# Will this change to a Trainium2 kernel pass its check?

The kernel runs 3 model parts in a row (siglip, confl, internlm) on the 8 cores of one Trainium2 chip. It is written with Tile and Bass and kept as a source tree under src/, which a build step joins into one file. The check builds it, runs it in the instruction-level simulator with the race detector on, and compares the outputs with a reference. The source before the change passes.

## The change

~~~diff
--- a/src/common/attention.py
+++ b/src/common/attention.py
@@ -8,6 +8,7 @@
 def score(nc, a, s, n, i, q, k):
     if n + i > 1:
         nc.tensor.wait_ge(s.at_e, n + i - 1)
+        warm(nc, a, 1, i % 2)
     nc.tensor.matmul(a.f32(i % 2), q(i % 2, i // 2), k(i % 2), start=True, stop=True).then_inc(s.at_s, 1)
 def peak(nc, a, s, n, i):
     nc.vector.wait_ge(s.at_s, n + i + 1)
--- a/src/schedule.py
+++ b/src/schedule.py
@@ -71,16 +71,16 @@
     siglip.start(nc, a, s, stream, S("b_q"), finish)
     siglip.mixes(nc, a, s, stream)
     table(nc, a, ACT.Gelu_apprx_tanh, 0)
-    for h in range(2):
-        siglip.collect(nc, a, s, stream, h)
-        siglip.settle(nc, a, s, h)
-        own.launch(nc, a, s, h, 0, 288)
+    siglip.collect(nc, a, s, stream, 0)
+    siglip.settle(nc, a, s, 0)
+    own.launch(nc, a, s, 0, 0, 288)
     nc.tensor.wait_ge(s.at_x, 4)
     tables.norms(nc, a, s, stream)
     nc.vector.wait_ge(s.tab_act, 7)
     nc.tensor.wait_ge(s.tab_act, 7)
+    siglip.collect(nc, a, s, stream, 1)
     up_bias = a["vecS"][:, vs.col["b_up"] : vs.col["b_up"] + 4], S("b_up_t")
-    siglip.up(nc, a, s, stream, 0, up_bias, {})
+    siglip.up(nc, a, s, stream, 0, up_bias, {0: lambda: siglip.settle(nc, a, s, 1), 1: lambda: own.launch(nc, a, s, 1, 0, 288)})
     vectors.columns(nc, a, vt, a["rowT"], a.f32(4, 15), (s.vec_in3, 16), s.vec_pe)
     vectors.keep(nc, a.f32(4, 15), a["taps"][:, :], (s.vec_pe, 3), s.vec_dve)
     vectors.keep(nc, a["colC"][:, 0 : vc.w], a["vecC"][:, 0 : vc.w], (s.vec_in2, 16 * len(vc.loads)), s.vec_dve)
@@ -136,8 +136,7 @@
         got(h, 4, "b_pw2", 1.0)
         go(h, 4, 3)
         out(h, 4)
-    for c in range(5, 8):
-        key(c)
+        key(6 - h)
     up2 = lambda j, h, hooks: ff.up(nc, a, s, stream, h, "f2", 18 + 4 * j, 5, C("b_f2up"), cplan.F2UP, hooks)
     down2 = lambda j, h, hooks, later=None: ff.down(nc, a, s, stream, h, "f2", 18 + 4 * j, (48 + 4 * j, 34 + 4 * j, 14), cplan.F2DOWN, hooks, later)
     up2(0, 1, {})
@@ -156,6 +155,7 @@
     nc.gpsimd.wait_ge(s.gat[1], 96)
     for send in rest:
         send()
+    key(7)
 def tail(nc, a, s, stream, full):
     got = lambda: chain.collect(nc, a, s, 0, 5, cplan.ROW["b_f2down"][1], 0.5, stream.at(cplan.B_F2))
     outputs.send(nc, s, full[1], a["y1_1"][:, :], 1, s.yout1)
~~~

## Review

The diff alters three places: the score function in attention.py, the siglip loop in schedule.py, and the placement of key calls. This look asks what schedule.py holds around the second hunk of the diff: which instructions stand between collect, settle, launch and up.

~~~text
$ cat -n src/schedule.py | sed -n '40,116p'
40	    entry.residual_load(nc, a, s, ins, nc.gpsimd.partition_id())
41	    nc.tensor.wait_ge(s.col_act, 1)
42	    vectors.columns(nc, a, vs, a["rowS"], ps, loaded, s.vec_pe, slice(18, None))
43	def later_loads(nc, a, s, stream, ins):
44	    nc.sync.wait_ge(s.v_pe, 4)
45	    iplan.values(nc, a, stream, ins, 0)
46	    nc.sync.wait_ge(s.vec_pe, 3)
47	    for h in range(2):
48	        nc.sync.wait_ge(s.gat[h], 16)
49	        nc.sync.wait_ge(s.up_pe, 5 * h + 1)
50	        iplan.keys(nc, a, stream, ins, range(4 + 2 * h, 6 + 2 * h))
51	    nc.sync.wait_ge(s.gat[1], 48)
52	    iplan.weights(nc, a, stream, ins)
53	    iplan.last(nc, a, stream, ins)
54	    iplan.values(nc, a, stream, ins, 2)
55	    iplan.values(nc, a, stream, ins, 3)
56	    nc.sync.wait_ge(s.dn_pe, 40)
57	    nc.sync.wait_ge(s.conv, 16)
58	    iplan.values(nc, a, stream, ins, 1)
59	def blocks(nc, a, s, stream, vs, vc, vt, full):
60	    S, C = (lambda n: a["vecS"][:, vs.col[n] :]), (lambda n: a["vecC"][:, vc.col[n] :])
61	    C1 = lambda n: C(n)[:, 0:1]
62	    key = lambda c: keys.chunk(nc, a, s, stream, c, (4, 7))
63	    got = lambda h, k, row, factor: chain.collect(nc, a, s, h, k, cplan.ROW[row][1], factor, stream.at(cplan.ROW[row][0]))
64	    take = lambda h: chain.handover(nc, a, s, h, 1, 288, stream.at(splan.BD))
65	    go = lambda h, k, n: chain.settle(nc, a, s, h, k, n)
66	    out = lambda h, k: own.launch(nc, a, s, h, k, 256)
67	    def finish():
68	        vectors.keep(nc, a.f32(7, vs.w), a["vecS"][:, 0 : vs.w], (s.vec_pe, 2), s.vec_dve)
69	        for eng in (nc.scalar, nc.vector, nc.tensor):
70	            eng.wait_ge(s.vec_dve, 1)
71	    siglip.start(nc, a, s, stream, S("b_q"), finish)
72	    siglip.mixes(nc, a, s, stream)
73	    table(nc, a, ACT.Gelu_apprx_tanh, 0)
74	    for h in range(2):
75	        siglip.collect(nc, a, s, stream, h)
76	        siglip.settle(nc, a, s, h)
77	        own.launch(nc, a, s, h, 0, 288)
78	    nc.tensor.wait_ge(s.at_x, 4)
79	    tables.norms(nc, a, s, stream)
80	    nc.vector.wait_ge(s.tab_act, 7)
81	    nc.tensor.wait_ge(s.tab_act, 7)
82	    up_bias = a["vecS"][:, vs.col["b_up"] : vs.col["b_up"] + 4], S("b_up_t")
83	    siglip.up(nc, a, s, stream, 0, up_bias, {})
84	    vectors.columns(nc, a, vt, a["rowT"], a.f32(4, 15), (s.vec_in3, 16), s.vec_pe)
85	    vectors.keep(nc, a.f32(4, 15), a["taps"][:, :], (s.vec_pe, 3), s.vec_dve)
86	    vectors.keep(nc, a["colC"][:, 0 : vc.w], a["vecC"][:, 0 : vc.w], (s.vec_in2, 16 * len(vc.loads)), s.vec_dve)
87	    for eng in (nc.scalar, nc.vector):
88	        eng.wait_ge(s.vec_dve, 3)
89	    tables.expand(nc, a, s, stream, a["taps"])
90	    siglip.down(nc, a, s, stream, 0, {})
91	    siglip.up(nc, a, s, stream, 1, up_bias, {2: lambda: take(0), 4: lambda: go(0, 1, 0)})
92	    siglip.down(nc, a, s, stream, 1, {1: lambda: out(0, 1)})
93	    table(nc, a, ACT.Silu, 1)
94	    tables.turn(nc, a, s)
95	    up1 = lambda h, hooks: ff.up(nc, a, s, stream, h, "f1", 10 + 4 * h, 2, C("b_f1up"), cplan.F1UP, hooks)
96	    down1 = lambda h, hooks: ff.down(nc, a, s, stream, h, "f1", 10 + 4 * h, (24 + 4 * h, 18 + 4 * h, 6), cplan.F1DOWN, hooks)
97	    up1(0, {2: lambda: take(1), 3: lambda: go(1, 1, 0)})
98	    down1(0, {0: lambda: out(1, 1)})
99	    nc.tensor.wait_ge(s.tab_dve, 3)
100	    key(0)
101	    up1(1, {1: lambda: got(0, 2, "b_f1down", 0.5), 2: lambda: go(0, 2, 1), 3: lambda: out(0, 2)})
102	    down1(1, {})
103	    cqkv.project(nc, a, s, stream, 0, 3, (26, 6), C1, {1: lambda: got(1, 2, "b_f1down", 0.5), 2: lambda: go(1, 2, 1)})
104	    out(1, 2)
105	    cqkv.rotate(nc, a, s, 0)
106	    cqkv.project(nc, a, s, stream, 1, 3, (26, 6), C1)
107	    table(nc, a, ACT.Exp, 2)
108	    cqkv.rotate(nc, a, s, 1)
109	    for h in range(2):
110	        outputs.send(nc, s, full[0], a[f"y0_{h}"][:, :], h, s.yout0)
111	    attn.run(nc, a, s, stream, 8, 4, (32, 26, 6))
112	    table(nc, a, ACT.Sigmoid, 3)
113	    for h in range(2):
114	        got(h, 3, "b_o", 1.0)
115	        go(h, 3, 2)
116	        out(h, 3)
~~~

Lines 74 to 83 show collect, settle and launch for both halves before the at_x wait and tables.norms. This look asks where functions such as collect, settle, launch, up and score are defined, and where calls of warm and key and the semaphores at_x and at_e occur.

~~~text
$ grep -rnE 'def (warm|collect|settle|launch|up|norms|chunk|mixes|handover|score)\b|warm\(|at_x|at_e\b|siglip =|import .*siglip|keys\.chunk|[^a-z]key\(' src
src/schedule.py:14:from src.siglip import layer as siglip
src/schedule.py:62:    key = lambda c: keys.chunk(nc, a, s, stream, c, (4, 7))
src/schedule.py:78:    nc.tensor.wait_ge(s.at_x, 4)
src/schedule.py:100:    key(0)
src/schedule.py:117:    key(1)
src/schedule.py:121:    key(2)
src/schedule.py:129:        keys.chunk(nc, a, s, stream, c, (2, 3))
src/schedule.py:140:        key(c)
src/internlm/mix.py:34:def collect(nc, a, s, arrived):
src/internlm/spread.py:27:def launch(nc, a, s):
src/internlm/keys.py:3:def chunk(nc, a, s, stream, c, banks):
src/common/warm.py:1:def warm(nc, a, n, bank):
src/common/mlp.py:5:def up(nc, a, s, h, n, K, w, sizes, func, bias, arrived, loaded, hooks):
src/common/own.py:49:def launch(nc, a, s, h, k, W):
src/common/attention.py:8:def score(nc, a, s, n, i, q, k):
src/common/attention.py:10:        nc.tensor.wait_ge(s.at_e, n + i - 1)
src/common/attention.py:20:    nc.scalar.activation(a["P"][:, i % 3, :], a.f32(i % 2), ACT.Exp, bias=sm[:, 0:1], accum_out=sm[:, 1:2]).then_inc(s.at_e, 1)
src/common/attention.py:23:    v.wait_ge(s.at_e, n + i + 1)
src/common/attention.py:52:    nc.vector.tensor_scalar(mix(i % 2, i // 4), region(a, i, dh, rows), bias(i % 2), None, ALU.add).then_inc(s.at_x, 1)
src/common/attention.py:59:    warm(nc, a, 12, PV[0][0])
src/common/sems.py:2:at_s at_m at_e at_p at_t at_c at_v at_x
src/confl/ff.py:5:def up(nc, a, s, stream, h, f, n, arrived, bias, load, hooks):
src/confl/chain.py:4:def collect(nc, a, s, h, k, row, factor, *loaded):
src/confl/chain.py:7:def handover(nc, a, s, h, k, Ws, *loaded):
src/confl/chain.py:22:def settle(nc, a, s, h, k, n):
src/confl/tables.py:33:def norms(nc, a, s, stream):
src/confl/attn.py:16:        mlp.down(nc, a, s, h, before, D, lhs, [128], a["cw_o"], [(s.at_x, outs + 2 * h + 2)], stream.at(plan.WO), True, {})
src/siglip/layer.py:27:def mixes(nc, a, s, stream):
src/siglip/layer.py:49:    ready = [(s.at_x, 2 * h + 1), (s.at_x, 2 * h + 2)]
src/siglip/layer.py:51:def settle(nc, a, s, h):
src/siglip/layer.py:54:def up(nc, a, s, stream, h, bias, hooks):
src/siglip/layer.py:63:def collect(nc, a, s, stream, h):
~~~

Lines 74 to 83 leave the third hunk unseen: key calls move relative to the conv section. This look asks what stands between line 112 and the tail function in schedule.py.

~~~text
$ cat -n src/schedule.py | sed -n '112,172p'
112	    table(nc, a, ACT.Sigmoid, 3)
113	    for h in range(2):
114	        got(h, 3, "b_o", 1.0)
115	        go(h, 3, 2)
116	        out(h, 3)
117	    key(1)
118	    nc.tensor.wait_ge(s.dn_act, 30)
119	    nc.tensor.wait_ge(s.dn_dve, 10)
120	    conv.glu(nc, a, s, stream, 0, 4, C1)
121	    key(2)
122	    conv.glu(nc, a, s, stream, 1, 4, C1)
123	    table(nc, a, ACT.Silu, 4)
124	    nc.tensor.wait_ge(s.kt_act, 6)
125	    iqkv.fold(nc, a, s, stream, C("ilm_g0"), 0)
126	    conv.taps(nc, a, s)
127	    iqkv.fold(nc, a, s, stream, C("ilm_g1"), 1)
128	    for c in (3, 4):
129	        keys.chunk(nc, a, s, stream, c, (2, 3))
130	    conv.norm(nc, a, s, C1)
131	    nc.tensor.wait_ge(s.kt_act, 10)
132	    for j, h in enumerate((1, 0)):
133	        conv.project(nc, a, s, stream, h, (40 + 4 * j, 30 + 2 * j, 10 + 2 * j), {})
134	    nc.tensor.wait_ge(s.cv_dve, 4)
135	    for h in (1, 0):
136	        got(h, 4, "b_pw2", 1.0)
137	        go(h, 4, 3)
138	        out(h, 4)
139	    for c in range(5, 8):
140	        key(c)
141	    up2 = lambda j, h, hooks: ff.up(nc, a, s, stream, h, "f2", 18 + 4 * j, 5, C("b_f2up"), cplan.F2UP, hooks)
142	    down2 = lambda j, h, hooks, later=None: ff.down(nc, a, s, stream, h, "f2", 18 + 4 * j, (48 + 4 * j, 34 + 4 * j, 14), cplan.F2DOWN, hooks, later)
143	    up2(0, 1, {})
144	    down2(0, 1, {})
145	    up2(1, 0, {3: lambda: got(1, 5, "b_f2down", 0.5)})
146	    def last_norm():
147	        own.average(nc, a, s, 1, 5)
148	        chain.final(nc, a, s, 1, 5)
149	        spread.square(nc, a, s)
150	    def last_spread():
151	        spread.average(nc, a, s, 11)
152	        spread.normalize(nc, a, s)
153	    rest = []
154	    down2(1, 0, {0: last_norm, 2: last_spread}, rest)
155	    spread.launch(nc, a, s)
156	    nc.gpsimd.wait_ge(s.gat[1], 96)
157	    for send in rest:
158	        send()
159	def tail(nc, a, s, stream, full):
160	    got = lambda: chain.collect(nc, a, s, 0, 5, cplan.ROW["b_f2down"][1], 0.5, stream.at(cplan.B_F2))
161	    outputs.send(nc, s, full[1], a["y1_1"][:, :], 1, s.yout1)
162	    iqkv.project(nc, a, s, 6, got)
163	    table(nc, a, ACT.Exp, 5)
164	    own.average(nc, a, s, 0, 5)
165	    iqkv.rotate(nc, a, s, stream)
166	    chain.final(nc, a, s, 0, 5)
167	    nc.gpsimd.wait_ge(s.y_dve, 4)
168	    outputs.send(nc, s, full[1], a["y1_0"][:, :], 0, s.yout1)
169	    scores.cached(nc, a, s)
170	    scores.softmax(nc, a, s)
171	def run(tc, ins, outs):
172	    nc = tc.nc
~~~

The grep listed src/internlm/keys.py:3 as the definition behind the moved key calls, and lines 135 to 140 put key(5) to key(7) after both halves, while the change puts key(7) after line 158. This look asks which banks, counts and engines chunk uses.

~~~text
$ cat -n src/internlm/keys.py | sed -n '1,30p'
1	from src.internlm import plan
2	GROUP = 8
3	def chunk(nc, a, s, stream, c, banks):
4	    t = nc.tensor
5	    t.wait_ge(*stream.at(plan.KEYS + c + c // 4))
6	    for i in range(2):
7	        ps, n = a.b16(banks[i]), 2 * c + i
8	        if n > 1:
9	            t.wait_ge(s.kt_act, n - 1)
10	        for b in range(GROUP):
11	            x = t.transpose(ps[:, b * 128 : b * 128 + 128], a["kTc"][:, GROUP * n + b, :], a["ident"][:, :])
12	        x.then_inc(s.kt_pe, 1)
13	        nc.scalar.wait_ge(s.kt_pe, n + 1)
14	        nc.scalar.copy(a["kTc"][:, GROUP * n : GROUP * n + GROUP, :].rearrange("p b s -> p (b s)"), ps).then_inc(s.kt_act, 1)
~~~

The grep put score and the warm call at src/common/attention.py, where the first hunk adds a warm into bank i % 2. This look asks who reads bank i % 2, what the at_e and at_m counts mean there, and where at_x is raised.

~~~text
$ cat -n src/common/attention.py | sed -n '1,75p'
1	from concourse import mybir
2	from src.common.warm import warm
3	ALU = mybir.AluOpType
4	ACT = mybir.ActivationFunctionType
5	AX = mybir.AxisListType
6	COMBOS = 8
7	PV = ((2, 3), (4, 7))
8	def score(nc, a, s, n, i, q, k):
9	    if n + i > 1:
10	        nc.tensor.wait_ge(s.at_e, n + i - 1)
11	    nc.tensor.matmul(a.f32(i % 2), q(i % 2, i // 2), k(i % 2), start=True, stop=True).then_inc(s.at_s, 1)
12	def peak(nc, a, s, n, i):
13	    nc.vector.wait_ge(s.at_s, n + i + 1)
14	    nc.vector.tensor_reduce(a["sm"][:, i % 4, 0:1], a.f32(i % 2), AX.X, ALU.max, negate=True).then_inc(s.at_m, 1)
15	def power(nc, a, s, n, i):
16	    sm = a["sm"][:, i % 4, :]
17	    nc.scalar.wait_ge(s.at_m, n + i + 1)
18	    if n + i > 2:
19	        nc.scalar.wait_ge(s.at_t, n + i - 2)
20	    nc.scalar.activation(a["P"][:, i % 3, :], a.f32(i % 2), ACT.Exp, bias=sm[:, 0:1], accum_out=sm[:, 1:2]).then_inc(s.at_e, 1)
21	def scale(nc, a, s, n, i):
22	    v, sm, P = nc.vector, a["sm"][:, i % 4, :], a["P"][:, i % 3, :]
23	    v.wait_ge(s.at_e, n + i + 1)
24	    v.reciprocal(sm[:, 2:3], sm[:, 1:2])
25	    v.drain()
26	    v.tensor_scalar(P, P, sm[:, 2:3], None, ALU.mult).then_inc(s.at_p, 1)
27	def turn(nc, a, s, n, i):
28	    t, P, ps = nc.tensor, a["P"][:, i % 3, :], a.f32(5 + i % 2)
29	    t.wait_ge(s.at_p, n + i + 1)
30	    if n + i > 1:
31	        t.wait_ge(s.at_c, n + i - 1)
32	    for c in range(4):
33	        x = t.matmul(ps[:, c * 128 : c * 128 + 128], P[:, c * 128 : c * 128 + 128], a["ident"][:, :], start=True, stop=True, skip_group_check=True)
34	    x.then_inc(s.at_t, 1)
35	def keep(nc, a, s, n, i):
36	    nc.scalar.wait_ge(s.at_t, n + i + 1)
37	    if n + i > 1:
38	        nc.scalar.wait_ge(s.at_v, n + i - 1)
39	    nc.scalar.copy(a["PT"][:, i % 2, :], a.f32(5 + i % 2)).then_inc(s.at_c, 1)
40	def region(a, i, dh, rows):
41	    lo = rows * (i % 2)
42	    return a.bank[PV[i // 4][i % 2]][lo : lo + dh, 0:256]
43	def weigh(nc, a, s, n, i, v, dh, rows):
44	    nc.tensor.wait_ge(s.at_c, n + i + 1)
45	    c0 = (i // 2 % 2) * 128
46	    po = region(a, i, dh, rows)[:, c0 : c0 + 128]
47	    for c in range(4):
48	        x = nc.tensor.matmul(po, v(c, i % 2), a["PT"][:, i % 2, c * 128 : c * 128 + 128], start=c == 0, stop=c == 3, skip_group_check=True)
49	    x.then_inc(s.at_v, 1)
50	def out(nc, a, s, n, i, mix, bias, dh, rows):
51	    nc.vector.wait_ge(s.at_v, n + i + 1)
52	    nc.vector.tensor_scalar(mix(i % 2, i // 4), region(a, i, dh, rows), bias(i % 2), None, ALU.add).then_inc(s.at_x, 1)
53	def run(nc, a, s, n, q, k, v, mix, bias, dh, rows):
54	    score(nc, a, s, n, 0, q, k)
55	    peak(nc, a, s, n, 0)
56	    power(nc, a, s, n, 0)
57	    score(nc, a, s, n, 1, q, k)
58	    peak(nc, a, s, n, 1)
59	    warm(nc, a, 12, PV[0][0])
60	    for i in range(COMBOS + 1):
61	        if i < COMBOS:
62	            if i + 1 < COMBOS:
63	                power(nc, a, s, n, i + 1)
64	            scale(nc, a, s, n, i)
65	            if i + 2 < COMBOS:
66	                score(nc, a, s, n, i + 2, q, k)
67	                peak(nc, a, s, n, i + 2)
68	            turn(nc, a, s, n, i)
69	            keep(nc, a, s, n, i)
70	        if i:
71	            weigh(nc, a, s, n, i - 1, v, dh, rows)
72	            if (i - 1) % 4 > 1:
73	                out(nc, a, s, n, i - 1, mix, bias, dh, rows)
~~~

The grep placed siglip's mixes, settle, up and collect in src/siglip/layer.py lines 27 to 63. This look asks what collect, settle and up use, since the second hunk moves half 1's collect past tables.norms and the tab_act waits, and its settle into up.

~~~text
$ cat -n src/siglip/layer.py | sed -n '1,75p'
1	from concourse import mybir
2	from src.common import attention, exchange, mlp, own, vectors
3	from src.siglip import entry, plan, qkv
4	from src.siglip.config import D, DH, EPS, FF, K, W
5	ACT = mybir.ActivationFunctionType
6	def start(nc, a, s, stream, rows, finish):
7	    for pair in range(2):
8	        for j in range(2):
9	            entry.statistics(nc, a, 2 * pair + j, stream.at(plan.X0 + 2 * pair + j))
10	        entry.normalize(nc, a, s, pair)
11	        if pair == 0:
12	            qkv.scale(nc, a, s, stream, 0)
13	        for j in range(2):
14	            entry.turn(nc, a, s, 2 * pair + j)
15	            entry.keep(nc, a, s, 2 * pair + j)
16	        if pair == 0:
17	            qkv.scale_k(nc, a, s, stream)
18	            finish()
19	        else:
20	            qkv.scale(nc, a, s, stream, 2)
21	        qkv.keys(nc, a, s, pair)
22	    qkv.fold(nc, a, s, stream)
23	    qkv.biases(nc, a, s, rows)
24	    qkv.keep(nc, a, s)
25	    qkv.values(nc, a, s)
26	    entry.residual(nc, a, s)
27	def mixes(nc, a, s, stream):
28	    q = lambda hd, t: a["qT"][0:DH, hd, t * 128 : t * 128 + 128]
29	    k = lambda hd: a["kT"][0:DH, hd, :]
30	    v = lambda c, hd: a["V"][:, c, hd * DH : hd * DH + DH]
31	    mix = lambda hd, h: a["mixT"][0:DH, hd, h * 256 : h * 256 + 256]
32	    bias = lambda hd: a["qkvb"][0:DH, 4 + hd : 5 + hd]
33	    for sem in (s.qk_dve, s.qk_act, s.v_act, s.v_dve):
34	        nc.tensor.wait_ge(sem, 2)
35	    nc.gpsimd.wait_ge(s.v_pe, 4)
36	    nc.gpsimd.wait_ge(s.res_pe, 2)
37	    exchange.credit(nc, s, s.free, *(a[n][:] for n in ("recv0", "recv1", "hall0", "hall1")))
38	    nc.gpsimd.wait_ge(s.free, exchange.ARRIVE)
39	    nc.vector.wait_ge(s.res_act, 2)
40	    nc.tensor.wait_ge(s.res_act, 2)
41	    vectors.spread(nc, a, (4, 7), a["brow"][:, 2:4, :], a["normS"], (stream.at(plan.GM), stream.at(plan.BM)), (s.tab_pe, 0), (s.tab_act, 0))
42	    nc.tensor.wait_ge(s.tab_act, 2)
43	    nc.vector.wait_ge(s.tab_act, 2)
44	    attention.run(nc, a, s, 0, q, k, v, mix, bias, DH, 0)
45	    for h in range(2):
46	        project(nc, a, s, stream, h)
47	def project(nc, a, s, stream, h):
48	    lhs = lambda m, u: a["mixT"][0:DH, m, h * 256 + u * 128 : h * 256 + u * 128 + 128]
49	    ready = [(s.at_x, 2 * h + 1), (s.at_x, 2 * h + 2)]
50	    mlp.down(nc, a, s, h, (6 * h, 3 * h, 3 * h), D, lhs, [DH, DH], a["sw_o"], ready, stream.at(plan.WO), True, {})
51	def settle(nc, a, s, h):
52	    own.average(nc, a, s, h, 0)
53	    own.normalize(nc, a, s, h, 0, W, EPS, a["normS"][:, 0, :], a["normS"][:, 1, :])
54	def up(nc, a, s, stream, h, bias, hooks):
55	    cols = a["sw_up"][:, :, 0:512].rearrange("p c (q m) -> p c m q", m=4)
56	    w = lambda c, m: cols[:, c, m, :] if m < 4 else a["sw_up"][:, c, 512:538]
57	    mlp.up(nc, a, s, h, 5 * h, K, w, FF, ACT.Gelu_apprx_tanh, lambda m: bias[0][:, m : m + 1] if m < 4 else bias[1][:, 0:1], 1, stream.at(plan.UP), hooks)
58	def down(nc, a, s, stream, h, hooks):
59	    lhs = lambda m, u: a[f"hid{h}"][0 : FF[m], m, u * 128 : u * 128 + 128]
60	    ready = [(s.up_act, 5 * h + m + 1) for m in range(5)]
61	    nc.tensor.wait_ge(*stream.at(plan.DOWN_T))
62	    mlp.down(nc, a, s, h, (12 + 6 * h, 6 + 6 * h, 6), D, lhs, FF, a["sw_down"], ready, stream.at(plan.DOWN), False, hooks)
63	def collect(nc, a, s, stream, h):
64	    own.total(nc, a, s, h, 0, W, a["brow"][:, 0, 0:W], stream.at(plan.BO))
65	    own.update(nc, a, s, h, 0, W)
~~~

The grep showed that the moved key calls run through keys.chunk, and the listing of schedule.py that line 124 waits on kt_act. This look asks which lines of src wait on or raise the kt counts, the gat counts and tab_act, since the moves may change their order.

~~~text
$ grep -rnE 'kt_[a-z]+|s\.gat|tab_act|tab_pe|up_pe|own_|vec_pe' src
src/schedule.py:36:    vectors.columns(nc, a, vs, a["rowS"], ps, loaded, s.vec_pe, slice(0, 18))
src/schedule.py:37:    nc.scalar.wait_ge(s.vec_pe, 1)
src/schedule.py:42:    vectors.columns(nc, a, vs, a["rowS"], ps, loaded, s.vec_pe, slice(18, None))
src/schedule.py:46:    nc.sync.wait_ge(s.vec_pe, 3)
src/schedule.py:48:        nc.sync.wait_ge(s.gat[h], 16)
src/schedule.py:49:        nc.sync.wait_ge(s.up_pe, 5 * h + 1)
src/schedule.py:51:    nc.sync.wait_ge(s.gat[1], 48)
src/schedule.py:68:        vectors.keep(nc, a.f32(7, vs.w), a["vecS"][:, 0 : vs.w], (s.vec_pe, 2), s.vec_dve)
src/schedule.py:80:    nc.vector.wait_ge(s.tab_act, 7)
src/schedule.py:81:    nc.tensor.wait_ge(s.tab_act, 7)
src/schedule.py:84:    vectors.columns(nc, a, vt, a["rowT"], a.f32(4, 15), (s.vec_in3, 16), s.vec_pe)
src/schedule.py:85:    vectors.keep(nc, a.f32(4, 15), a["taps"][:, :], (s.vec_pe, 3), s.vec_dve)
src/schedule.py:124:    nc.tensor.wait_ge(s.kt_act, 6)
src/schedule.py:131:    nc.tensor.wait_ge(s.kt_act, 10)
src/schedule.py:156:    nc.gpsimd.wait_ge(s.gat[1], 96)
src/schedule.py:184:        for sem, n in ((s.gat[1], 96), (s.y_dve, 3), (s.yout0, 16 * 8), (s.il_dve, 1), (s.dn_act, 42), (s.dn_dve, 14), (s.up_act, 26), *(stream.at(iplan.ISIN + c) for c in range(4))):
src/internlm/spread.py:14:def average(nc, a, s, own_done):
src/internlm/spread.py:16:    nc.tensor.wait_ge(s.own_dve[1], own_done)
src/internlm/spread.py:29:    exchange.gather(nc, s, a["hall1"][:, :, 0:256], a["hsend1"][:, 0:256], s.gat[1])
src/internlm/scores.py:10:    t.wait_ge(s.kt_act, 16)
src/internlm/qkv.py:18:    v.wait_ge(s.gat[1], ARRIVE * arrived)
src/internlm/qkv.py:19:    nc.scalar.wait_ge(s.gat[1], ARRIVE * arrived)
src/internlm/keys.py:9:            t.wait_ge(s.kt_act, n - 1)
src/internlm/keys.py:12:        x.then_inc(s.kt_pe, 1)
src/internlm/keys.py:13:        nc.scalar.wait_ge(s.kt_pe, n + 1)
src/internlm/keys.py:14:        nc.scalar.copy(a["kTc"][:, GROUP * n : GROUP * n + GROUP, :].rearrange("p b s -> p (b s)"), ps).then_inc(s.kt_act, 1)
src/common/mlp.py:7:    t.wait_ge(s.gat[h], ARRIVE * arrived)
src/common/mlp.py:15:        i.then_inc(s.up_pe, 1)
src/common/mlp.py:16:        nc.scalar.wait_ge(s.up_pe, n + m + 1)
src/common/own.py:9:    t.wait_ge(s.own_dve[h], 2 * k)
src/common/own.py:17:    i.then_inc(s.own_pe[h], 1)
src/common/own.py:20:    v.wait_ge(s.own_pe[h], 2 * k + 1)
src/common/own.py:30:    v.scalar_tensor_tensor(mv[:, 1:2], mv[:, 0:1], mv[:, 0:1], mv[:, 1:2], ALU.mult, ALU.add).then_inc(s.own_dve[h], 1)
src/common/own.py:32:    nc.tensor.wait_ge(s.own_dve[h], 2 * k + 1)
src/common/own.py:33:    nc.tensor.matmul(a.f32(BANK + h, 2), a["gsum"][:, :], a["mv"][:, h, :], start=True, stop=True).then_inc(s.own_pe[h], 1)
src/common/own.py:36:    v.wait_ge(s.own_pe[h], 2 * k + 2)
src/common/own.py:48:    v.transpose(a[f"hsend{h}"][:, 0:W].rearrange("p (c t) -> p c t", c=K), xn.rearrange("p (q c) -> p c q", c=K)).then_inc(s.own_dve[h], 1)
src/common/own.py:50:    nc.gpsimd.wait_ge(s.own_dve[h], 2 * k + 2)
src/common/own.py:51:    exchange.gather(nc, s, a[f"hall{h}"][:, :, 0:W], a[f"hsend{h}"][:, 0:W], s.gat[h])
src/common/own.py:52:    nc.gpsimd.wait_ge(s.gat[h], ARRIVE * (k + 1))
(55 lines in all)
~~~

Layer.py lines 51 to 65 route collect and settle to own.total, own.update, own.average and own.normalize; in keys.py the tensor engine waits for kt_act before it writes a bank (line 9, for n > 1), and the scalar engine waits for kt_pe before it reads it (line 13). The hazards so far are shared banks, counts of own_dve and a gat wait. Which banks and counts does own.py use?

~~~text
$ cat -n src/common/own.py | sed -n '1,60p'
1	from concourse import mybir
2	from src.common import exchange
3	from src.common.exchange import ARRIVE
4	from src.common.rsqrt import rsqrt
5	ALU = mybir.AluOpType
6	BANK = 5
7	def total(nc, a, s, h, k, W, bias, *loaded):
8	    t, ps, recv, sel = nc.tensor, a.f32(BANK + h, W), a[f"recv{h}"], a["sel"]
9	    t.wait_ge(s.own_dve[h], 2 * k)
10	    for load in loaded:
11	        t.wait_ge(*load)
12	    t.matmul(ps[:, :], a["selg"][:, :], bias, start=True, stop=False, skip_group_check=True)
13	    for u in range(2):
14	        t.wait_ge(s.sct[h][u], ARRIVE * (k + 1))
15	        for g in range(4):
16	            i = t.matmul(ps[32 * g : 32 * g + 32, :], sel[:, u, :], recv[:, u, g * W : g * W + W], start=False, stop=u == 1, skip_group_check=True)
17	    i.then_inc(s.own_pe[h], 1)
18	def update(nc, a, s, h, k, W, factor=1.0):
19	    v, x = nc.vector, a["xown"][:, h, 0:W]
20	    v.wait_ge(s.own_pe[h], 2 * k + 1)
21	    v.scalar_tensor_tensor(x, a.f32(BANK + h, W), factor, x, ALU.mult, ALU.add)
22	    v.drain()
23	    rows(nc, a, s, h, W)
24	def rows(nc, a, s, h, W):
25	    v, st, mv = nc.vector, a["st"][:, h, :], a["mv"][:, h, :]
26	    v.bn_stats(st, a["xown"][:, h, 0:W])
27	    v.drain()
28	    v.bn_aggr(mv, st)
29	    v.drain()
30	    v.scalar_tensor_tensor(mv[:, 1:2], mv[:, 0:1], mv[:, 0:1], mv[:, 1:2], ALU.mult, ALU.add).then_inc(s.own_dve[h], 1)
31	def average(nc, a, s, h, k):
32	    nc.tensor.wait_ge(s.own_dve[h], 2 * k + 1)
33	    nc.tensor.matmul(a.f32(BANK + h, 2), a["gsum"][:, :], a["mv"][:, h, :], start=True, stop=True).then_inc(s.own_pe[h], 1)
34	def moments(nc, a, s, h, k, eps):
35	    v, ps, tot = nc.vector, a.f32(BANK + h, 2), a["tot"][:, h, :]
36	    v.wait_ge(s.own_pe[h], 2 * k + 2)
37	    v.tensor_scalar(tot[:, 1:2], ps[:, 1:2], eps, None, ALU.add)
38	    v.drain()
39	    v.scalar_tensor_tensor(tot[:, 2:3], ps[:, 0:1], ps[:, 0:1], tot[:, 1:2], ALU.mult, ALU.subtract)
40	    return ps[:, 0:1], rsqrt(v, tot[:, 2:3], a["nw"][:, h, :, 0:1])
41	def normalize(nc, a, s, h, k, W, eps, gain, bias):
42	    v, xn, tmp, K = nc.vector, a[f"xn{h}"][:, 0:W], a[f"tmp{h}"][:, 0:W], W // 32
43	    mean, r = moments(nc, a, s, h, k, eps)
44	    v.scalar_tensor_tensor(tmp, a["xown"][:, h, 0:W], mean, gain, ALU.subtract, ALU.mult)
45	    v.drain()
46	    v.scalar_tensor_tensor(xn, tmp, r, bias, ALU.mult, ALU.add)
47	    v.drain()
48	    v.transpose(a[f"hsend{h}"][:, 0:W].rearrange("p (c t) -> p c t", c=K), xn.rearrange("p (q c) -> p c q", c=K)).then_inc(s.own_dve[h], 1)
49	def launch(nc, a, s, h, k, W):
50	    nc.gpsimd.wait_ge(s.own_dve[h], 2 * k + 2)
51	    exchange.gather(nc, s, a[f"hall{h}"][:, :, 0:W], a[f"hsend{h}"][:, 0:W], s.gat[h])
52	    nc.gpsimd.wait_ge(s.gat[h], ARRIVE * (k + 1))
~~~

The grep put the tensor gat wait at src/common/mlp.py line 7 and up_pe at line 15. The hooks 0 and 1 in the second hunk run inside up. This look asks which banks up and down write, what they wait for, and where hooks run.

~~~text
$ cat -n src/common/mlp.py | sed -n '1,60p'
1	from concourse import mybir
2	from src.common import exchange, tokens
3	from src.common.exchange import ARRIVE
4	ACT = mybir.ActivationFunctionType
5	def up(nc, a, s, h, n, K, w, sizes, func, bias, arrived, loaded, hooks):
6	    t, hall, hid = nc.tensor, a[f"hall{h}"], a[f"hid{h}"]
7	    t.wait_ge(s.gat[h], ARRIVE * arrived)
8	    t.wait_ge(*loaded)
9	    for m, rows in enumerate(sizes):
10	        ps = a.f32((n + m) % 2, 256)
11	        if n + m > 1:
12	            t.wait_ge(s.up_act, n + m - 1)
13	        for c in range(K):
14	            i = t.matmul(ps[0:rows, :], w(c, m), tokens.half(hall, c), start=c == 0, stop=c == K - 1)
15	        i.then_inc(s.up_pe, 1)
16	        nc.scalar.wait_ge(s.up_pe, n + m + 1)
17	        nc.scalar.activation(hid[0:rows, m, :], ps[0:rows, :], func, bias=bias(m)[0:rows, 0:1]).then_inc(s.up_act, 1)
18	        hooks.get(m, lambda: None)()
19	def pieces(D):
20	    return [(u, lo, min(512, D - lo)) for u in range(2) for lo in range(0, D, 512)]
21	def down(nc, a, s, h, n, D, lhs, sizes, w, ready, loaded, both, hooks, later=None):
22	    t, part, count = nc.tensor, a[f"part{h}"], len(pieces(D)) // 2
23	    t.wait_ge(*loaded)
24	    t.wait_ge(s.dn_act, n[1])
25	    t.wait_ge(s.dn_dve, n[2])
26	    for q, (u, lo, cols) in enumerate(pieces(D)):
27	        ps, dve = a.f32(2 + q % 2, cols), both and q % 2
28	        if q > 1:
29	            t.wait_ge(*((s.dn_dve, n[2] + q // 2) if dve else (s.dn_act, n[1] + (q // 2 if both else q - 1))))
30	        for m, rows in enumerate(sizes):
31	            if q == 0 or (u == 1 and lo == 0):
32	                t.wait_ge(*ready[m] if q == 0 else ready[-1])
33	            i = t.matmul(ps, lhs(m, u), w[0:rows, m, lo : lo + cols], start=m == 0, stop=m == len(sizes) - 1)
34	        i.then_inc(s.dn_pe, 1)
35	        eng = nc.vector if dve else nc.scalar
36	        eng.wait_ge(s.dn_pe, n[0] + q + 1)
37	        out = part[:, u, lo : lo + cols]
38	        (eng.tensor_copy(out, ps) if dve else eng.copy(out, ps)).then_inc(s.dn_dve if dve else s.dn_act, 1)
39	        hooks.get(q, lambda: None)()
40	        if q % count == count - 1:
41	            u and hooks.get("last", lambda: None)()
42	            copies = n[1] + (q // 2 if both else q) + 1, n[2] + ((q + 1) // 2 if both else 0)
43	            send = lambda u=u, copies=copies: scatter(nc, a, s, h, u, D, copies)
44	            send() if later is None else later.append(send)
45	def scatter(nc, a, s, h, u, D, copies):
46	    nc.gpsimd.wait_ge(s.dn_act, copies[0])
47	    nc.gpsimd.wait_ge(s.dn_dve, copies[1])
48	    exchange.scatter(nc, s, a[f"recv{h}"][:, u : u + 1, 0:D], a[f"part{h}"][:, u : u + 1, 0:D], s.sct[h][u])
~~~

Own.py lines 6 to 8 and 33 use bank 5 + h, so half 1 lies in bank 6; mlp.py lines 10 and 27 use banks 0 to 3. On the hazard of shared banks: which other lines place data in banks, above all 4 and 7 for key(7) and 6 for half 1, and what does warm write?

~~~text
$ grep -rnE 'a\.b16\(|bank\[|a\.f32\((4|5|6|7|b|k|n\b|ps|BANK\))|nc\.tensor\.matmul\(a\.|ps = a\.f32\(|def warm|nc\.tensor\.matmul\(.*bank|spread\(nc, a,' src
src/schedule.py:35:    ps, loaded = a.f32(7, vs.w), (s.vec_in, 16 * len(vs.loads))
src/schedule.py:68:        vectors.keep(nc, a.f32(7, vs.w), a["vecS"][:, 0 : vs.w], (s.vec_pe, 2), s.vec_dve)
src/schedule.py:84:    vectors.columns(nc, a, vt, a["rowT"], a.f32(4, 15), (s.vec_in3, 16), s.vec_pe)
src/schedule.py:85:    vectors.keep(nc, a.f32(4, 15), a["taps"][:, :], (s.vec_pe, 3), s.vec_dve)
src/internlm/mix.py:6:    t, ps = nc.tensor, a.f32(5, 256)
src/internlm/mix.py:24:            x = t.matmul(a.f32(bank), a["mixI"][:, g * 128 : g * 128 + 128], a["iw_o"][:, g, n * 512 : n * 512 + 512], start=g == 0, stop=g == 1)
src/internlm/mix.py:28:        (eng.tensor_copy if n % 2 else eng.copy)(part[:, n * 512 : n * 512 + 512], a.f32(bank)).then_inc(sem, 1)
src/internlm/mix.py:35:    t, ps, recv = nc.tensor, a.f32(6, 256), flat(a["recv0"])
src/internlm/spread.py:17:    nc.tensor.matmul(a.f32(BANK, 1), a["gsum"][:, :], a["mv"][:, 1, 0:1], start=True, stop=True).then_inc(s.il_pe, 1)
src/internlm/scores.py:44:    pt = a.b16(4, 256)
src/internlm/qkv.py:50:    pt = a.b16(1, 256)
src/internlm/keys.py:7:        ps, n = a.b16(banks[i]), 2 * c + i
src/common/warm.py:1:def warm(nc, a, n, bank):
src/common/warm.py:4:        nc.tensor.matmul(a.f32(bank), a["ident"][:, :], zeros, start=True, stop=True, skip_group_check=True)
src/common/arena.py:21:        return [self.t[n][(slice(None),) * len(self.t[n].shape)] for n in names] + [self.bank[b][:, :] for b in banks]
src/common/arena.py:25:        return self.bank[i][:, 0:n]
src/common/arena.py:27:        return self.bank[i][:, :].bitcast(BF16)[:, 0:n]
src/common/mlp.py:10:        ps = a.f32((n + m) % 2, 256)
src/common/vectors.py:38:def spread(nc, a, banks, rows, out, loaded, pe, act):
src/common/vectors.py:44:        ps, k = a.f32(banks[j // per]), min(per, n - j)
src/common/own.py:33:    nc.tensor.matmul(a.f32(BANK + h, 2), a["gsum"][:, :], a["mv"][:, h, :], start=True, stop=True).then_inc(s.own_pe[h], 1)
src/common/attention.py:11:    nc.tensor.matmul(a.f32(i % 2), q(i % 2, i // 2), k(i % 2), start=True, stop=True).then_inc(s.at_s, 1)
src/common/attention.py:28:    t, P, ps = nc.tensor, a["P"][:, i % 3, :], a.f32(5 + i % 2)
src/common/attention.py:39:    nc.scalar.copy(a["PT"][:, i % 2, :], a.f32(5 + i % 2)).then_inc(s.at_c, 1)
src/common/attention.py:42:    return a.bank[PV[i // 4][i % 2]][lo : lo + dh, 0:256]
src/confl/tables.py:27:        x = t.transpose(a.b16(7)[:, n * 128 : n * 128 + 128], a["cexp"][:, n, :], a["ident"][:, :])
src/confl/tables.py:31:        x = v.tensor_copy(dst[:, :].rearrange("e (p t) -> e t p", t=4), a.b16(7)[:, 512 * i : 512 * i + 512].rearrange("e (t p) -> e t p", t=4))
src/confl/tables.py:35:    vectors.spread(nc, a, (4, 7, 4, 7), a["rowL"][:, 0:8, :], a["normL"], loaded, (s.tab_pe, 2), (s.tab_act, 2))
src/confl/tables.py:37:    vectors.spread(nc, a, (4,), a["rowL"][:, 8:10, :], a["normO"], (), (s.tab_pe, 6), (s.tab_act, 6))
src/confl/conv.py:59:        nc.tensor.transpose(a.b16(5 + h, 256)[:, (t % 2) * 128 : (t % 2) * 128 + 128], a["cn"][:, t, :], a["ident"][:, :]).then_inc(s.cv_tr, 1)
src/confl/conv.py:62:            nc.scalar.activation(a["mixT"][:, 0, h * 256 : h * 256 + 256], a.b16(5 + h, 256), ACT.Silu, bias=vec("b_dw"), scale=vec("g_dw")).then_inc(s.cv_act, 1)
src/confl/qkv.py:35:        x = t.transpose(a.b16(VT, 256)[:, u * 128 : u * 128 + 128], a["vraw"][:, h, u * 128 : u * 128 + 128], a["ident"][:, :])
src/confl/qkv.py:47:    nc.scalar.copy(a["V"][:, 2 * h : 2 * h + 2, 0:128], a.b16(VT, 256).rearrange("p (u e) -> p u e", u=2)).then_inc(s.rot_act, 1)
src/siglip/layer.py:41:    vectors.spread(nc, a, (4, 7), a["brow"][:, 2:4, :], a["normS"], (stream.at(plan.GM), stream.at(plan.BM)), (s.tab_pe, 0), (s.tab_act, 0))
src/siglip/qkv.py:38:        ps = a.f32(BANKS[g])[0:DH, h * 256 : h * 256 + 256]
src/siglip/qkv.py:59:        ps = a.f32(u, QKV)
src/siglip/entry.py:33:            i = p.transpose(a.b16(b + t % 2)[:, o : o + 128], xn[:, c, :], a["ident"][:, :])
src/siglip/entry.py:37:    view = lambda b, n: a.b16(b + t % 2)[:, 0 : n * 128].rearrange("p (c t) -> p c t", c=n)
src/siglip/entry.py:49:        ps, r = a.f32(5 + h, W), slice(32 * h, 32 * h + 32)
~~~

The earlier grep showed norms at src/confl/tables.py line 33; the second hunk moves collect(1) and settle(1) past it and past the tab_act 7 waits of schedule lines 80 and 81. This look asks which banks and buffers norms and the other table functions write.

~~~text
$ cat -n src/confl/tables.py | sed -n '1,60p'
1	from concourse import mybir
2	from src.common import vectors
3	from src.confl import plan
4	from src.confl.config import TAPS
5	ALU = mybir.AluOpType
6	def expand(nc, a, s, stream, taps):
7	    v, cs, ident = nc.vector, a["cs"], a["ident"]
8	    for i in range(2):
9	        v.wait_ge(*stream.at(plan.COS + i))
10	        for t in range(4):
11	            e = a["cexp"][:, 4 * i + t, :].rearrange("p (h z e) -> p h z e", h=2, z=2)
12	            src = cs[:, i, t, :].unsqueeze(1).broadcast_to([128, 2, 32])
13	            v.tensor_scalar(e[:, :, 0, :], src, -1.0 if i else 1.0, None, ALU.mult)
14	            x = v.tensor_copy(e[:, :, 1, :], src)
15	    x.then_inc(s.tab_dve, 1)
16	    sw = a["swap"][:, :].rearrange("p (b z e) -> p b z e", b=2, z=2)
17	    idv = ident[:, :].rearrange("p (b z e) -> p b z e", b=2, z=2)
18	    for z in range(2):
19	        v.tensor_copy(sw[:, :, z, :], idv[:, :, 1 - z, :])
20	    for j in range(TAPS):
21	        v.tensor_scalar(a["diag"][:, j, :], ident[:, :], taps[:, j : j + 1], None, ALU.mult)
22	    v.memset(a["uT"][:, :], 0.0).then_inc(s.tab_dve, 1)
23	def turn(nc, a, s):
24	    t, v = nc.tensor, nc.vector
25	    t.wait_ge(s.tab_dve, 1)
26	    for n in range(8):
27	        x = t.transpose(a.b16(7)[:, n * 128 : n * 128 + 128], a["cexp"][:, n, :], a["ident"][:, :])
28	    x.then_inc(s.tab_pe, 1)
29	    v.wait_ge(s.tab_pe, 8)
30	    for i, dst in enumerate((a["cosT"], a["sinT"])):
31	        x = v.tensor_copy(dst[:, :].rearrange("e (p t) -> e t p", t=4), a.b16(7)[:, 512 * i : 512 * i + 512].rearrange("e (t p) -> e t p", t=4))
32	    x.then_inc(s.tab_dve, 1)
33	def norms(nc, a, s, stream):
34	    loaded = [stream.at(plan.NORMS + i) for i in range(10)]
35	    vectors.spread(nc, a, (4, 7, 4, 7), a["rowL"][:, 0:8, :], a["normL"], loaded, (s.tab_pe, 2), (s.tab_act, 2))
36	    nc.tensor.wait_ge(s.tab_act, 5)
37	    vectors.spread(nc, a, (4,), a["rowL"][:, 8:10, :], a["normO"], (), (s.tab_pe, 6), (s.tab_act, 6))
~~~

The last lines put norms in banks 4 and 7 and spread.average, listed at internlm/spread.py line 17, in a BANK not yet known, which decides whether key(7) overwrites it. Tables write normL and normO. Where is each BANK set, and where do kTc, normL, brow, recv1 and hall1 lie in memory?

~~~text
$ grep -rnE '^(BANK|BANKS|VT|PAIR)\b|import .*BANK|(^|[^["f])["'"'"']?\b(kTc|normL|normO|brow|rowL|selg|recv1|hall1|hsend1|xn1|tmp1|hid1|mixT)\b|[^[]f"(xn|tmp|hsend|hid|recv|hall)\{|t, ps.* = .*a\.f32|for .* in .*\(4, 7\)' src
src/schedule.py:18:TAIL = "junk hI it1 it2 rot vN snew qb qI sT im isum iP iPb idiag iPT hall1 ident ident32 ics iw_qkv kTc xown recv0 sel selg brow st mv tot nw tmp0 normO gsum y1_0 y1_1"
src/internlm/mix.py:6:    t, ps = nc.tensor, a.f32(5, 256)
src/internlm/mix.py:35:    t, ps, recv = nc.tensor, a.f32(6, 256), flat(a["recv0"])
src/internlm/spread.py:7:BANK = 6
src/internlm/scores.py:7:    t, ps = nc.tensor, a.f32(2, 256)
src/common/arena.py:5:BANKS = 8
src/common/consts.py:6:    ident, sel, gsum, selg, perm, fold = (a[n] for n in ("ident", "sel", "gsum", "selg", "perm", "fold"))
src/common/consts.py:15:    v.tensor_copy(selg[:, :].rearrange("p (g t) -> p g t", g=4), ident[0:4, 0:4].unsqueeze(2).broadcast_to([4, 4, 32]))
src/common/plan.py:15:    yield chain(0, 2176, ("ident", [128, 128], BF), ("sel", [128, 2, 32], BF), ("gsum", [128, 128], F), ("selg", [4, 128], BF), ("perm", [128, 128], BF),
src/common/plan.py:18:                ("brow", [4, 8, 288], BF), ("qkvb", [128, 6], F))
src/common/plan.py:19:    yield chain(11072, 22528, ("xown", [128, 2, 288], F), ("xn0", [128, 288], BF), ("xn1", [128, 288], BF), ("tmp0", [128, 288], F), ("tmp1", [128, 288], F),
src/common/plan.py:20:                ("normO", [128, 2, 256], BF), ("hsend0", [128, 288], BF), ("hsend1", [128, 288], BF), ("st", [128, 2, 6], F),
src/common/plan.py:22:    yield chain(22528, 55296, ("hall0", [128, 8, 288], BF), ("hall1", [128, 8, 288], BF), ("part0", [128, 2, 1152], BF), ("part1", [128, 2, 1152], BF),
src/common/plan.py:23:                ("recv0", [128, 2, 1152], BF), ("recv1", [128, 2, 1152], BF), ("hid0", [128, 5, 256], BF), ("hid1", [128, 5, 256], BF))
src/common/plan.py:28:                ("PT", [128, 2, 512], BF), ("mixT", [128, 2, 512], BF), ("sm", [128, 4, 4], F))
src/common/plan.py:35:    yield chain(77536, 86272, ("rowL", [4, 10, 256], BF))
src/common/plan.py:44:    yield chain(175584, SLAB, ("kTc", [128, 128, 128], BF), ("ics", [128, 2, 64], BF))
src/common/plan.py:47:    yield chain(86272, 94464, ("normS", [128, 2, 288], BF), ("normL", [128, 8, 256], BF))
src/common/own.py:6:BANK = 5
src/common/own.py:8:    t, ps, recv, sel = nc.tensor, a.f32(BANK + h, W), a[f"recv{h}"], a["sel"]
src/siglip/layer.py:37:    exchange.credit(nc, s, s.free, *(a[n][:] for n in ("recv0", "recv1", "hall0", "hall1")))
src/siglip/qkv.py:6:BANKS = (4, 7, 5, 6)
~~~

The last grep showed spread's BANK is 6, so key(7) in banks 4 and 7 misses it, and placed kTc at 175584, normL behind normS in the chain from 86272, and brow, recv1 and hall1 in other chains. Still unread: the banks of internlm's project and of conv, what follows schedule line 184, and the rest of warm.

## Verdict

1. The change adds a warm matmul in score, moves half 1's collect behind norms and its settle and launch into up(0), and spreads key(5) to key(7).
2. Warm writes bank i % 2 after the at_e wait of attention.py line 10. Power (line 20) raises that count after reading the bank for i - 2, and power waits for peak through at_m (line 17). The score matmul then overwrites the bank on the same engine. This hazard is closed.
3. Half 1 uses bank 6 (own.py lines 6 to 8, 33); norms uses 4 and 7 (tables.py lines 35, 37), up uses 0 and 1 (mlp.py line 10). own_dve[1] and own_pe[1] belong to half 1. This hazard is closed.
4. Up(0) waits for gat[0], which launch(0) precedes; half 1's average waits for own_dve[1], raised by the earlier collect. No cycle appears in these lines.
5. Norms writes normL behind normS in the chain from 86272, and normO in its own place in the chain from 11072; brow, recv1 and hall1 lie in other chains (plan.py lines 18 to 23, 47). Later key loads target kTc from 175584.
6. key(6 - h) gives 5, then 6, and key(7) follows, so kt_act order holds; scores.py line 10 waits for 16. spread.average uses bank 6.
7. Open: iqkv.project's and conv's banks, and what follows schedule line 184, whose list lacks kt_act. This weighs most and is likely harmless.

Forecast: passes.

## The check

~~~text
tile_stack_siglip_confl_internlm.py: 37 modules, 1353 lines
Relative error of output 0 in the simulator: 3.627e-03
Relative error of output 1 in the simulator: 4.877e-03
Relative error of output 2 in the simulator: 6.304e-03
1 passed
~~~

## What the pass rests on

The check passed, so the open items did not fire there. The added warm overwrites a bank that has held scores, and its place after the at_e wait is what protects peak and power. This look asks how many columns and rows warm writes and what it reads.

~~~text
$ cat -n src/common/warm.py | sed -n '1,10p'
1	def warm(nc, a, n, bank):
2	    zeros = a["sel"][:, 0, 16:17].broadcast_to([128, 512])
3	    for _ in range(n):
4	        nc.tensor.matmul(a.f32(bank), a["ident"][:, :], zeros, start=True, stop=True, skip_group_check=True)
5	def table(nc, a, func, i):
6	    nc.scalar.activation(a["junk"][0:1, i : i + 1], a["ident32"][0:1, 0:1], func)
~~~

Warm.py lines 2 to 4 show that warm overwrites all 512 columns of the bank with the product of a column of sel, so its place decides the safety of live scores. This patch asks whether placing warm ahead of the at_e wait makes the check fail, and with which error.

The order in score of src/common/attention.py keeps the new warm behind the at_e wait. That count is raised by power (line 20) after it has read bank i % 2 for i - 2, and power follows peak through at_m. With warm ahead of the wait, the tensor engine overwrites bank i % 2 while peak on the vector engine and power on the scalar engine may still read it. The score matmul stays guarded. No other wait on the tensor engine stands between score(1) and the warm of score(2), so the kernel should fail with a data race.

~~~diff
--- a/src/common/attention.py
+++ b/src/common/attention.py
@@ -7,8 +7,8 @@
 PV = ((2, 3), (4, 7))
 def score(nc, a, s, n, i, q, k):
     if n + i > 1:
+        warm(nc, a, 1, i % 2)
         nc.tensor.wait_ge(s.at_e, n + i - 1)
-        warm(nc, a, 1, i % 2)
     nc.tensor.matmul(a.f32(i % 2), q(i % 2, i // 2), k(i % 2), start=True, stop=True).then_inc(s.at_s, 1)
 def peak(nc, a, s, n, i):
     nc.vector.wait_ge(s.at_s, n + i + 1)
~~~

The race detector should stop the run with RaceCondition on PSUM bank 0 or 1, between the warm matmul on the tensor engine and the read by power on the scalar engine or by peak on the vector engine.

~~~text
tile_stack_siglip_confl_internlm.py: 37 modules, 1353 lines
E   concourse.bass_interp.WorkerRaceCondition: Worker process crashed during simulation: 1 (exit code 1), 2 (exit code 1), 3 (exit code 1), 4 (exit code 1), 5 (exit code 1), 6 (exit code 1), 7 (exit code 1), 8 (exit code 1)
E   Worker 1 raised bass_rust.PsumBankConflict: PSUM bank conflict (core 0): PE WRITE(bank0) and the earlier Activation READ(bank0) both use PSUM bank 0, partitions 0-31, and nothing orders them: the earlier instruction is Activation instruction #31 and engine PE is only synchronized with Activation instructions through #30. Two engines may not access one 2048-byte PSUM bank within the same 32-partition quadrant at the same time, reads included and whether or not their bytes overlap (here partitions 0-127 on Activation and 0-127 on PE): the bank is one single-ported RAM per partition and the hardware does not arbitrate. On trn2 the NEFF runs to completion and NRT reports TRAINIUM_NC_ERROR_TYPE_PSUM_COLLISION (NRT_EXEC_COMPLETED_WITH_ERR, code 1004), a colliding read can return corrupted data and a colliding Activation or DVE write is mostly dropped; measured for every pairing of a PE write, an Activation read or write and a DVE read or write in one block, clean across quadrants and across banks. Order the two with a semaphore wait, or put them on different banks. (neuron-cc's schedul
E   Prior Instruction I-803 : ACT Activation wait:S[at_m]>=1 out=[dt.bfloat16@timed_kernel/P_148_set:[[1536, 128], [1, 512]], dt.float32@timed_kernel/sm_151_set+1:[[16, 128], [1, 1]]] in=[dt.float32@bank0_set:[[512, 128], [1, 512]], dt.float32@timed_kernel/sm_151_set:[[16, 128], [1, 1]], 1, 0] func=ActivationFunctionType.Exp  update:S[at_e]++1 layer=timed_kernel
E   Current Instruction I-825 :  PE Matmult out=[dt.float32@bank0_set:[[512, 128], [1, 512]]] in=[dt.bfloat16@timed_kernel/sel_95_set+16:[[64, 128], [0, 512]], dt.bfloat16@timed_kernel/ident_94_set:[[128, 128], [1, 128]]] start_tensor_calc=True stop_tensor_calc=True tile_size=(128, 128) tile_position=(0, 0)  layer=timed_kernel
E   Prior READ AP: PhysicalAccessPattern(ap=[[512, 128], [1, 512]], offset=0, dtype=dt.float32, dynamic_ap_info=None, memref='bank0', memsetref='bank0_set', shape_register=None, bass_ap=None)
E   Current WRITE AP: PhysicalAccessPattern(ap=[[512, 128], [1, 512]], offset=0, dtype=dt.float32, dynamic_ap_info=None, memref='bank0', memsetref='bank0_set', shape_register=None, bass_ap=None)
E   Prior Instruction Traceback:
E     File "test_sim_stack_siglip_confl_internlm.py", line 1161, in test_tile_stack_siglip_confl_internlm
E       _rtest()
E     File "test_sim_stack_siglip_confl_internlm.py", line 867, in test_tile_stack_siglip_confl_internlm
E       _ret = tile_stack_siglip_confl_internlm_kernel(tc, ins, outs)
E     File "src/main.py:6, in tile_stack_siglip_confl_internlm_kernel
E       schedule__run(tc, ins, outs)
E     File "src/schedule.py:183, in schedule__run
E       schedule__blocks(nc, a, s, stream, vs, vc, vt, full)
E     File "src/schedule.py:72, in schedule__blocks
E       siglip_layer__mixes(nc, a, s, stream)
E     File "src/siglip/layer.py:44, in siglip_layer__mixes
E       common_attention__run(nc, a, s, 0, q, k, v, mix, bias, siglip_config__DH, 0)
E     File "src/common/attention.py:57, in common_attention__run
E       common_attention__power(nc, a, s, n, 0)
E     File "src/common/attention.py:21, in common_attention__power
E       nc.scalar.activation(a["P"][:, i % 3, :], a.f32(i % 2), common_attention__ACT.Exp, bias=sm[:, 0:1], accum_out=sm[:, 1:2]).then_inc(s.at_e, 1)
E   Current Instruction Traceback:
E     File "test_sim_stack_siglip_confl_internlm.py", line 1161, in test_tile_stack_siglip_confl_internlm
E       _rtest()
E     File "test_sim_stack_siglip_confl_internlm.py", line 867, in test_tile_stack_siglip_confl_internlm
E       _ret = tile_stack_siglip_confl_internlm_kernel(tc, ins, outs)
E     File "src/main.py:6, in tile_stack_siglip_confl_internlm_kernel
E       schedule__run(tc, ins, outs)
E     File "src/schedule.py:183, in schedule__run
E       schedule__blocks(nc, a, s, stream, vs, vc, vt, full)
E     File "src/schedule.py:72, in schedule__blocks
E       siglip_layer__mixes(nc, a, s, stream)
E     File "src/siglip/layer.py:44, in siglip_layer__mixes
E       common_attention__run(nc, a, s, 0, q, k, v, mix, bias, siglip_config__DH, 0)
E     File "src/common/attention.py:67, in common_attention__run
E       common_attention__score(nc, a, s, n, i + 2, q, k)
E     File "src/common/attention.py:10, in common_attention__score
E       common_warm__warm(nc, a, 1, i % 2)
E     File "src/common/warm.py:4, in common_warm__warm
E       nc.tensor.matmul(a.f32(bank), a["ident"][:, :], zeros, start=True, stop=True, skip_group_check=True)
E   (The other workers' errors are in this exception's `raised`, and on stderr.)
1 failed
~~~

## Why

In src/common/attention.py, score places the new warm matmul behind the wait on at_e. Power raises at_e after reading bank i % 2 for i - 2, and power itself waits on at_m, which peak raises; in this order the bank has been read before warm writes it. The changed kernel passed. With warm moved ahead of that wait and nothing else altered, worker 1 reported a PsumBankConflict: PE's write of bank 0, traced to warm, was not ordered after power's earlier Activation read. The runs isolate this order alone; half 1's later collect, settle and launch, and the spread key chunks, passed without a separate test.

In these runs, score's writes to bank i % 2 for n + i > 1 passed behind the at_e wait, and failed with warm ahead of it.

Read before the verdict: src/schedule.py:40-116, src/schedule.py:112-172, src/internlm/keys.py:1-30, src/common/attention.py:1-75, src/siglip/layer.py:1-75, src/common/own.py:1-60, src/common/mlp.py:1-60, src/confl/tables.py:1-60.
